# Will this change to a Trainium2 kernel pass its check?

The kernel runs 3 model parts in a row (sdxl, openelm, qwen317) on the 8 cores of one Trainium2 chip. It is written with Tile and Bass and kept as a source tree under src/, which a build step joins into one file. The check builds it, runs it in the instruction-level simulator with the race detector on, and compares the outputs with a reference. The source before the change passes.

## The change

~~~diff
--- a/src/main.py
+++ b/src/main.py
@@ -45,12 +45,12 @@
         stream.go("e_down", "q_down", hold=["rsR"])
         hand_over.run(k)
         e_qkv.exchange(k)
-        hand_over.send_out(k)
-        stream.go("q_gate0", "q_gate1", hold=["kvR"])
-        hand_over.store_out(k)
+        stream.go("q_gate0", hold=["kvR"])
         e_attn.run(k)
         e_ffn.gather(k)
-        stream.go("q_up0", "q_up1", hold=["e_hR"])
+        hand_over.send_out(k)
+        stream.go("q_gate1", "q_up0", "q_up1", hold=["e_hR"])
+        hand_over.store_out(k)
         e_ffn.run(k)
         e_ffn.exchange(k)
         q_intake.run(k)
--- a/src/openelm/ffn.py
+++ b/src/openelm/ffn.py
@@ -45,7 +45,7 @@
     t = k.t
     with section(k, "openelm_ffn") as s:
         s.act.eng.preload_act_table(Act.Silu)
-        warm(s, 12, 3, 1)
+        warm(s, 10, 3, 1)
         clear(s, t["y1R"])
         banks = Banks(s)
         down(s, banks, up(s, banks))
@@ -54,7 +54,7 @@
         s.finished(s.dve, t["e_sil"], t["e_hid"], *k.pair)
 def gather(k):
     t = k.t
-    all_gather(k, [(t["e_hR"][:], t["e_hS"][:].rearrange("p k n -> p (k n)"))])
+    all_gather(k, [(t["e_hR"][:], t["e_hS"][:].rearrange("p k n -> p (k n)"))], block=True)
 def exchange(k):
     t = k.t
     scatter_sums(k, t["e_rsR"], [t["e_rsS0"], t["e_rsS1"]], 4)
--- a/src/openelm/plan.py
+++ b/src/openelm/plan.py
@@ -16,7 +16,7 @@
     ("kvR", 139776, [128, 3, 256], BF16, "e_kv", "e_attn"),
     ("e_hR", 150528, [128, 8, 384], BF16, "e_ag", "e_ffn"),
     ("e_rsR", 156672, [128, 8, 384], BF16, "e_rs", "q_in"),
-    ("y1R", 166912, [128, 8, 384], BF16, "e_ffn", "q_sum"),
+    ("y1R", 61440, [128, 8, 384], BF16, "e_ffn", "q_sum"),
     ("ste", 132352, [128, 32], F32, "e_in", "q_in"),
     ("e_xn", 177152, [128, 384], BF16, "e_in", "e_attn"),
     ("e_hT", 178176, [128, 12, 32], BF16, "e_in", "e_in"),
--- a/src/openelm/qkv.py
+++ b/src/openelm/qkv.py
@@ -62,5 +62,5 @@
 def exchange(k):
     t = k.t
     send(k, [(t["kvR"][:].rearrange("p j (r e) -> p j r e", r=8), t["e_kvS"][:].rearrange("p (j e) -> p j e", j=3), "repeat",
-              "R p j e -> S p j R e", {})], [t["kvR"][:]], block=True)
+              "R p j e -> S p j R e", {})], [t["kvR"][:]])
 
--- a/src/sdxl/attn.py
+++ b/src/sdxl/attn.py
@@ -53,6 +53,7 @@
     def mix(self, i):
         s, t, m = self.s, self.s.k.t, SLOTS[i]
         heads = range(2 * i, 2 * i + m // 64)
+        warm(s, 2, 3, 1)
         for hd in heads:
             s.pe.wait(*self.put[hd])
         mp = s.k.pair[2 + i // 2][:, i % 2, 0:256]
--- a/src/sdxl/cross_kv.py
+++ b/src/sdxl/cross_kv.py
@@ -2,10 +2,17 @@
 from src.common.exchange import all_gather
 from src.common.fold import add_row, halves
 from src.common.order import section
+def spread(s, i, pair):
+    n, lane = add_row(s, pair, s.k.t["rows6"][:, 2 + i, :], alone=True), (s.dve, s.act)[i % 2]
+    lane.wait(s.pe, n)
+    out, src = halves(s.k.t["norm4"][:, i, :]), pair[:, :, 0:320]
+    return lane, lane.did(lane.eng.tensor_copy(out, src) if lane is s.dve else lane.eng.copy(out, src))
 def run(k):
     t = k.t
     with section(k, "cross_kv") as s:
         pe, act, dve = s.pe, s.act, s.dve
+        spread(s, 0, k.pair[0])
+        spread(s, 1, k.pair[1])
         put = []
         for half in range(2):
             ps = k.pair[3][:, half, :].bitcast(BF16).rearrange("p (k n) -> p k n", k=8)
@@ -16,23 +23,20 @@
             lane, out = (act, dve)[half], t["memT"][:, 8 * half:8 * half + 8, :]
             lane.wait(pe, n)
             put.append((lane, lane.did(lane.eng.tensor_copy(out, ps) if half else lane.eng.copy(out, ps))))
+        free = spread(s, 2, k.pair[2])
+        pe.wait(*put[0])
+        pe.wait(*put[1])
+        spread(s, 3, k.pair[3])
+        pe.wait(*free)
         ps = k.pair[2][:, 0, 0:320].rearrange("p (a n) -> p a n", a=2)
         for kk in range(16):
             pe.wait(*put[kk // 8])
             inst = pe.eng.matmul(ps, t["memT"][:, kk, :], t["s_wckv"][:, :, kk, :], start=kk == 0, stop=kk == 15)
-        n = pe.did(inst)
-        act.wait(pe, n)
+        act.wait(pe, pe.did(inst))
         act.did(act.eng.copy(t["ckvS"][:, :], k.pair[2][:, 0, 0:320]))
-        for i in range(4):
-            n, lane = add_row(s, k.pair[i % 2], t["rows6"][:, 2 + i, :], alone=True), (dve, act)[i % 2]
-            lane.wait(pe, n)
-            out, src = halves(t["norm4"][:, i, :]), k.pair[i % 2][:, :, 0:320]
-            n = lane.did(lane.eng.tensor_copy(out, src) if lane is dve else lane.eng.copy(out, src))
-            if i < 2:
-                pe.wait(lane, n)
         s.finished(pe, t["mem"], t["memT"], t["s_wckv"], t["ident"], t["rows6"], t["lanes2"])
-        s.finished(act, t["memT"], t["ckvS"], t["norm4"], k.pair[3], k.pair[2], k.pair[1])
-        s.finished(dve, t["memT"], t["norm4"], k.pair[3], k.pair[0])
+        s.finished(act, t["memT"], t["ckvS"], t["norm4"], k.pair[1], k.pair[2], k.pair[3])
+        s.finished(dve, t["memT"], t["norm4"], k.pair[0], k.pair[2], k.pair[3])
 def exchange(k):
     t = k.t
     all_gather(k, [(t["ckR"][:], t["ckvS"][:, 0:160]), (t["cvR"][:], t["ckvS"][:, 160:320])])
--- a/src/sdxl/ffn.py
+++ b/src/sdxl/ffn.py
@@ -60,7 +60,7 @@
     t = k.t
     with section(k, "sdxl_ffn") as s:
         s.act.eng.preload_act_table(Act.Gelu_apprx_tanh)
-        warm(s, 18, 3, 1)
+        warm(s, 11, 3, 1)
         clear(s, t["y0R"])
         make_orders(s)
         tables.make(s)
--- a/src/sdxl/plan.py
+++ b/src/sdxl/plan.py
@@ -23,7 +23,7 @@
     ("h3Ra", 146432, [128, 8, 320], BF16, "s_ag", "s_ffn"),
     ("h3Rb", 151552, [128, 8, 320], BF16, "s_ag", "s_ffn"),
     ("rsR", 156672, [128, 8, 640], BF16, "s_rs", "e_in"),
-    ("y0R", 166912, [128, 8, 640], BF16, "s_ffn", "e_ag"),
+    ("y0R", 166912, [128, 8, 640], BF16, "s_ffn", "e_ffn"),
     *((f"x{j}", 156672 + 2560 * j, [128, 1280], BF16, "setup", "s_self") for j in range(2)),
     *((f"xn{j}", 161792 + 2560 * j, [128, 1280], BF16, "s_self", "s_self") for j in range(2)),
     ("junk", 146432, [128, 1280], BF16, "s_self", "s_self"),
@@ -56,6 +56,6 @@
     ("hid", 187392, [128, 5, 512], BF16, "s_ffn", "s_ffn"),
     ("gel", 192512, [128, 2, 512], BF16, "s_ffn", "s_ffn"),
     *((f"rsS{m}", 194560 + 2560 * m, [128, 1280], BF16, "s_ffn", "s_rs") for m in range(4)),
-    ("y0", 204800, [128, 640], BF16, "e_in", "e_ag"),
+    ("y0", 204800, [128, 640], BF16, "e_in", "e_ffn"),
 ]
 
~~~

## Review

The change moves the hand-over transfers, changes two block=True orders, moves tile y1R and rewrites cross_kv. What order does src/main.py give to the sections, the stream steps and the hand_over steps before the change?

~~~text
$ cat -n src/main.py | sed -n '1,80p'
1	from src.common import consts, setup
2	from src.common.kernel import Kernel
3	from src.common.order import section
4	from src.common.stream import Stream
5	from src.openelm import attn as e_attn, ffn as e_ffn, hand_over, loads as e_loads, plan as e_plan, qkv as e_qkv, tables
6	from src.qwen317 import ffn as q_ffn, intake as q_intake, loads as q_loads, plan as q_plan
7	from src.sdxl import attn, cross_kv, ffn, loads as s_loads, plan as s_plan, qkv, rows
8	STEPS = ["setup", "s_self", "s_ckv", "s_mix", "s_oproj", "s_cq", "s_rows", "s_ag", "s_ffn", "s_rs", "e_in", "e_kv", "e_attn", "e_ag", "e_ffn", "e_rs",
9	         "q_in", "q_ag", "q_ffn", "q_rs", "q_sum", "end"]
10	ALL8, FOUR = ("core_a", "core_b", "hbm"), ("core_a", "core_b")
11	def input_shard_spec():
12	    spec = {n: (None, FOUR) for n in ("sdxl_w_q", "sdxl_w_k", "sdxl_w_v")}
13	    for n in ("sdxl_w_ck", "sdxl_w_cv", "sdxl_w_gate", "sdxl_w_up", "openelm_w_gate", "openelm_w_up", "qwen317_w_gate", "qwen317_w_up"):
14	        spec[n] = (None, ALL8)
15	    for n in ("sdxl_w_down", "openelm_w_down", "qwen317_w_down"):
16	        spec[n] = (ALL8, None)
17	    return spec | {"sdxl_b_gate": (ALL8,), "sdxl_b_up": (ALL8,)}
18	def tile_stack_sdxl_openelm_qwen317_kernel(tc, ins, outs):
19	    k = Kernel(tc, ins, outs, STEPS)
20	    t = k.t
21	    for table in (consts.REGIONS, s_plan.REGIONS, e_plan.REGIONS, q_plan.REGIONS):
22	        t.place_all(table)
23	    stream = Stream(k, s_loads.loads(k) | e_loads.loads(k) | q_loads.loads(k))
24	    with tc.manual_schedule():
25	        stream.go("x", "qkv")
26	        stream.go("mem", "wo", "wcq")
27	        setup.load_first(k)
28	        with section(k, "constants") as s:
29	            consts.make(s)
30	        qkv.run(k)
31	        qkv.exchange(k)
32	        setup.load(k)
33	        attn.run(k)
34	        attn.exchange(k)
35	        cross_kv.run(k)
36	        cross_kv.exchange(k)
37	        stream.go("wco", "gate", "up", hold=["mixR", "ckR", "cvR"])
38	        rows.run(k)
39	        ffn.gather(k)
40	        setup.burst(k, "small_tables", k.pool, tables.small_loads(k))
41	        stream.go("down", "e_qkv", "e_wo", "e_up", hold=["h3Ra", "h3Rb"])
42	        ffn.run(k)
43	        ffn.exchange(k)
44	        hand_over.finish(k)
45	        stream.go("e_down", "q_down", hold=["rsR"])
46	        hand_over.run(k)
47	        e_qkv.exchange(k)
48	        hand_over.send_out(k)
49	        stream.go("q_gate0", "q_gate1", hold=["kvR"])
50	        hand_over.store_out(k)
51	        e_attn.run(k)
52	        e_ffn.gather(k)
53	        stream.go("q_up0", "q_up1", hold=["e_hR"])
54	        e_ffn.run(k)
55	        e_ffn.exchange(k)
56	        q_intake.run(k)
57	        q_ffn.gather(k)
58	        q_intake.send_out(k)
59	        q_intake.store_out(k)
60	        q_ffn.run(k)
61	        q_ffn.exchange(k)
62	        q_ffn.finish(k)
~~~

The lines gave the order: hand_over.run, e_qkv.exchange, hand_over.send_out, stream step, hand_over.store_out, e_attn.run. How do hand_over.send_out and store_out read y0 and y0R?

~~~text
$ cat -n src/openelm/hand_over.py | sed -n '1,80p'
1	from src.common.kernel import Act
2	from src.common.order import section
3	from src.common.outputs import to_rank_zero
4	from src.openelm import qkv
5	from src.openelm.rows import intake
6	from src.sdxl import ffn
7	def finish(k):
8	    t = k.t
9	    with section(k, "sdxl_sum") as s:
10	        s.act.eng.preload_act_table_set("natural_log_exp_and_others")
11	        ffn.finish(s)
12	        s.finished(s.pe, k.pair[2], t["ident"], t["rsR"], t["identf"], t["permS"], t["resid"], t["lanes2"], t["row_down"])
13	        s.finished(s.act, t["y0"], k.pair[3])
14	        s.finished(s.dve, t["y0"], k.pair[3])
15	def run(k):
16	    t = k.t
17	    with section(k, "sdxl_to_openelm") as s:
18	        n = qkv.project(s, intake(s))
19	        qkv.turn(s, qkv.rotate(s, n))
20	        s.finished(s.pe, *(t[x] for x in ("ident", "pair4", "y0", "e_hT", "e_wq", "e_wkv", "e_rot", "e_xn", "ste")), *k.pair)
21	        s.finished(s.act, *(t[x] for x in ("e_xn", "ste", "epsc", "e_q5")), *k.pair)
22	        s.finished(s.dve, *(t[x] for x in ("e_xn", "ste", "vecs1", "e_hT", "resid", "e_q5", "e_rot", "e_sq", "e_tmp", "e_tab", "e_qT")), *k.pair)
23	        s.finished(s.pool, *(t[x] for x in ("e_q5", "e_tmp", "e_tab")))
24	def send_out(k):
25	    to_rank_zero(k, "y0", k.t["y0R"], k.t["y0"])
26	def store_out(k):
27	    t = k.t
28	    out = k.outs[0].rearrange("(h r u) (c f) -> c h u r f", h=2, r=8, c=2)
29	    for c in range(2):
30	        for h in range(2):
31	            rows = slice(64 * c + 32 * h, 64 * c + 32 * h + 32)
32	            k.sp.dma_start(out=out[c, h, :, 1:8], in_=t["y0R"][rows, 1:8])
33	            k.sp.dma_start(out=out[c, h, :, 0], in_=t["y0"][rows])
~~~

How does src/common/exchange.py build send, all_gather and the block option?

~~~text
$ cat -n src/common/exchange.py | sed -n '1,80p'
1	from src.common.peers import arms, route
2	ALL = [list(range(8))]
3	def send(k, sends, acquire, block=False):
4	    with k.tc.collective(replica_groups=ALL, shared_outs=acquire, sems=1) as cc:
5	        (recv,) = cc.sems
6	        inc = 0
7	        for dst, src, kind, pattern, sizes in sends:
8	            inc += cc.remote_dma_broadcast_einops(dst, src, remote_sem=recv, sizes=sizes or None, **{kind: pattern})
9	        cc.wait_inc(recv, inc, acquire=acquire, block_collective=block)
10	def all_gather(k, pairs, block=False, apart=False):
11	    if apart:
12	        with k.tc.collective(replica_groups=ALL, shared_outs=[dst for dst, _ in pairs], sems=len(pairs)) as cc:
13	            counts = [cc.remote_dma_broadcast_einops(dst, src, remote_sem=recv, repeat="R p f -> S p R f") for recv, (dst, src) in zip(cc.sems, pairs)]
14	            for recv, count, (dst, _) in zip(cc.sems, counts, pairs):
15	                cc.wait_inc(recv, count, acquire=[dst])
16	        return
17	    send(k, [(dst, src, "repeat", "R p f -> S p R f", {}) for dst, src in pairs], [dst for dst, _ in pairs], block)
18	def scatter_sums(k, dst, tiles, parts):
19	    rows = 16 * parts
20	    sends = [(dst[rows * m:rows * m + rows].rearrange_multi_partition("(c t) r f -> c t r f", c=parts), src[:], "rearrange",
21	              "R (S t) (c f) -> S c t R f", dict(c=parts)) for m, src in enumerate(tiles)]
22	    send(k, sends, [dst[:]])
23	def to_sibling(k, name, pairs):
24	    with k.tc.collective(replica_groups=ALL, shared_outs=[dst[:] for dst, _ in pairs], sems=len(pairs), stream=name) as cc:
25	        for rank, arm in arms(k):
26	            keywords, engines = route(arm, rank, rank ^ 1)
27	            for recv, (dst, src) in zip(cc.sems, pairs):
28	                cc.remote_dma(dst[:], src[:], remote_sem=recv, **keywords)
29	            for recv, (dst, _) in zip(cc.sems, pairs):
30	                cc.wait_inc(recv, engines, acquire=[dst[:]])
~~~

send_out calls to_rank_zero with y0R and y0, and send passes block to wait_inc as block_collective on one semaphore. Which collective, semaphore and acquire does to_rank_zero use?

~~~text
$ cat -n src/common/outputs.py | sed -n '1,60p'
1	from src.common.exchange import ALL
2	from src.common.peers import arms, route
3	def clear(s, *buffers):
4	    for buffer in buffers:
5	        s.pool.did(s.pool.eng.memset(buffer[:], 0.0))
6	    s.finished(s.pool, *buffers)
7	def to_rank_zero(k, name, dst, src):
8	    with k.tc.collective(replica_groups=ALL, shared_outs=[dst[:]], sems=1, stream=name) as cc:
9	        (recv,) = cc.sems
10	        for rank, arm in arms(k):
11	            if rank:
12	                cc.remote_dma(dst[:, rank, :], src[:], remote_sem=recv, **route(arm, rank, 0)[0])
13	            else:
14	                cc.wait_entry_barrier(synchronizes=[])
15	                cc.wait_inc(recv, sum(route(arm, 0, r)[1] for r in range(1, 8)), acquire=[dst[:]])
~~~

How does src/common/stream.py issue a step and what does its hold argument do?

~~~text
$ cat -n src/common/stream.py | sed -n '1,80p'
1	RING = 6
2	def tiles(w, p=128):
3	    return w.rearrange("(k p) n -> p k n", p=p)
4	def runs(w, groups, tiles):
5	    return w.rearrange("(g p j) n -> p g j n", g=groups, j=tiles)
6	class Stream:
7	    def __init__(self, k, loads):
8	        self.k, self.loads, self.i = k, loads, 0
9	        self.sems = [k.tc.alloc_semaphore(f"stream{i}") for i in range(RING)]
10	    def issue(self, done, steps):
11	        sp, counts = self.k.sp, [0] * RING
12	        for step in steps:
13	            for tensor, part, source in self.loads[step]:
14	                r = self.i % RING
15	                if counts[r]:
16	                    sp.wait_ge(self.sems[r], counts[r])
17	                sp.dma_start(out=part, in_=source).then_inc(self.sems[r], 16)
18	                counts[r] += 16
19	                done.setdefault((self.sems[r], counts[r]), []).append(tensor[:])
20	                self.i += 1
21	        return self.sems[r], counts[r]
22	    def go(self, *steps, hold=()):
23	        k, done = self.k, {}
24	        with k.tc.tile_critical(name="stream_" + steps[0], done=done):
25	            for name in hold:
26	                k.sp.keepalive_nop([k.sp.lower_ap(k.t[name][:])])
27	            last = self.issue(done, steps)
28	            done[last].extend(k.t[name][:] for name in hold)
~~~

Which tiles does src/openelm/plan.py place, at which offsets and between which steps, next to the new place 61440 of y1R?

~~~text
$ cat -n src/openelm/plan.py | sed -n '1,80p'
1	from src.common.arena import F32, BF16
2	REGIONS = [
3	    ("e_wq", 25600, [128, 12, 768], BF16, "s_ag", "e_in"),
4	    ("e_wkv", 44032, [128, 2, 12, 192], BF16, "s_ag", "e_in"),
5	    ("e_wo", 53248, [128, 6, 1536], BF16, "s_ag", "e_attn"),
6	    ("e_wg", 71680, [128, 12, 448], BF16, "s_ag", "e_ffn"),
7	    ("e_wu", 82432, [128, 12, 448], BF16, "s_ag", "e_ffn"),
8	    ("e_wdn", 93184, [112, 4, 1536], BF16, "s_rs", "e_ffn"),
9	    ("e_tab", 207360, [96, 4, 5, 32], F32, "s_ffn", "e_in"),
10	    ("e_mask", 209920, [128, 256], BF16, "s_ffn", "e_attn"),
11	    ("permE", 210432, [128, 128], BF16, "setup", "q_in"),
12	    ("e_cs", 210688, [96, 2, 32], BF16, "s_ag", "s_ffn"),
13	    ("e_g", 210816, [96, 2, 64], BF16, "s_ag", "s_ffn"),
14	    ("e_iq", 211072, [128, 1], F32, "s_ag", "s_ffn"),
15	    ("e_ik", 206080, [128, 256], BF16, "s_ffn", "s_ffn"),
16	    ("kvR", 139776, [128, 3, 256], BF16, "e_kv", "e_attn"),
17	    ("e_hR", 150528, [128, 8, 384], BF16, "e_ag", "e_ffn"),
18	    ("e_rsR", 156672, [128, 8, 384], BF16, "e_rs", "q_in"),
19	    ("y1R", 166912, [128, 8, 384], BF16, "e_ffn", "q_sum"),
20	    ("ste", 132352, [128, 32], F32, "e_in", "q_in"),
21	    ("e_xn", 177152, [128, 384], BF16, "e_in", "e_attn"),
22	    ("e_hT", 178176, [128, 12, 32], BF16, "e_in", "e_in"),
23	    ("e_q5", 179200, [96, 5, 64], F32, "e_in", "e_in"),
24	    ("e_tmp", 180480, [96, 4, 5, 32], F32, "e_in", "e_in"),
25	    ("e_rot", 183040, [96, 6, 64], BF16, "e_in", "e_in"),
26	    ("e_kvS", 183808, [128, 96], BF16, "e_in", "e_kv"),
27	    ("e_qT", 184064, [64, 3, 128], BF16, "e_in", "e_attn"),
28	    ("e_v", 184832, [128, 3, 2, 64], BF16, "e_attn", "e_attn"),
29	    ("e_P", 185600, [128, 3, 256], BF16, "e_attn", "e_attn"),
30	    ("e_sq", 187392, [96, 5, 64], F32, "e_in", "e_in"),
31	    ("e_PT", 187392, [128, 3, 2, 128], BF16, "e_attn", "e_attn"),
32	    ("e_mT", 188928, [128, 6, 32], BF16, "e_attn", "e_attn"),
33	    ("e_hS", 189440, [128, 12, 32], BF16, "e_attn", "e_ag"),
34	    ("e_hid", 190208, [112, 4, 256], BF16, "e_ffn", "e_ffn"),
35	    ("e_sil", 192512, [112, 2, 256], BF16, "e_ffn", "e_ffn"),
36	    *((f"e_rsS{m}", 194560 + 3072 * m, [128, 1536], BF16, "e_ffn", "e_rs") for m in range(2)),
37	    ("y1", 200704, [128, 384], BF16, "q_in", "q_ag"),
38	]
~~~

Which tiles of src/sdxl/plan.py lie at 61440 to 67584 and at 166912 to 177152?

~~~text
$ cat -n src/sdxl/plan.py | sed -n '1,80p'
1	from src.common.arena import F32, BF16
2	REGIONS = [
3	    ("s_wq", 0, [128, 10, 320], BF16, "setup", "s_self"),
4	    ("s_wk", 6400, [128, 10, 320], BF16, "setup", "s_self"),
5	    ("s_wv", 12800, [128, 10, 320], BF16, "setup", "s_self"),
6	    ("s_wckv", 19200, [128, 2, 16, 160], BF16, "setup", "s_ckv"),
7	    ("s_wo", 29440, [128, 12, 1280], BF16, "setup", "s_oproj"),
8	    ("s_wcq", 60160, [128, 10, 1280], BF16, "setup", "s_cq"),
9	    ("s_wco", 85760, [128, 10, 1280], BF16, "setup", "s_rows"),
10	    ("s_wg", 0, [128, 10, 640], BF16, "s_mix", "s_ffn"),
11	    ("s_wu", 12800, [128, 10, 640], BF16, "s_mix", "s_ffn"),
12	    ("s_wdn", 111360, [128, 5, 1280], BF16, "s_mix", "s_ffn"),
13	    ("permS", 130304, [128, 128], BF16, "setup", "e_in"),
14	    ("stl", 132352, [128, 20], F32, "s_rows", "s_rows"),
15	    ("resid", 133376, [128, 640], F32, "s_oproj", "end"),
16	    ("rows6", 166912, [2, 6, 640], BF16, "setup", "s_rows"),
17	    ("row_down", 135936, [2, 640], BF16, "setup", "e_in"),
18	    ("norm4", 161792, [128, 4, 640], BF16, "s_ckv", "s_rows"),
19	    ("xg", 199680, [128, 640], F32, "s_rows", "s_rows"),
20	    ("mixR", 139776, [128, 3, 256], BF16, "s_ckv", "s_rows"),
21	    ("ckR", 141312, [128, 8, 160], BF16, "s_ckv", "s_rows"),
22	    ("cvR", 143872, [128, 8, 160], BF16, "s_ckv", "s_rows"),
23	    ("h3Ra", 146432, [128, 8, 320], BF16, "s_ag", "s_ffn"),
24	    ("h3Rb", 151552, [128, 8, 320], BF16, "s_ag", "s_ffn"),
25	    ("rsR", 156672, [128, 8, 640], BF16, "s_rs", "e_in"),
26	    ("y0R", 166912, [128, 8, 640], BF16, "s_ffn", "e_ag"),
27	    *((f"x{j}", 156672 + 2560 * j, [128, 1280], BF16, "setup", "s_self") for j in range(2)),
28	    *((f"xn{j}", 161792 + 2560 * j, [128, 1280], BF16, "s_self", "s_self") for j in range(2)),
29	    ("junk", 146432, [128, 1280], BF16, "s_self", "s_self"),
30	    ("st1", 132608, [128, 64], F32, "s_self", "s_self"),
31	    ("st2", 132864, [128, 30], F32, "s_self", "s_self"),
32	    ("hT", 177152, [128, 10, 256], BF16, "s_self", "s_self"),
33	    ("qT", 187392, [128, 3, 256], BF16, "s_self", "s_self"),
34	    ("kTo", 188928, [128, 3, 256], BF16, "s_self", "s_self"),
35	    ("kTr", 190464, [128, 3, 256], BF16, "s_self", "s_self"),
36	    ("vo", 192000, [128, 2, 320], BF16, "s_self", "s_self"),
37	    ("vr", 193280, [128, 2, 320], BF16, "s_self", "s_self"),
38	    ("P", 194560, [128, 4, 512], BF16, "s_self", "s_self"),
39	    ("PT", 198656, [128, 2, 4, 256], BF16, "s_self", "s_self"),
40	    ("mixS", 202752, [128, 8, 3, 32], BF16, "setup", "s_ckv"),
41	    ("xr", 204800, [128, 640], BF16, "setup", "s_oproj"),
42	    ("mem", 111360, [128, 2048], BF16, "setup", "s_ckv"),
43	    ("memT", 115456, [128, 16, 128], BF16, "s_ckv", "s_ckv"),
44	    ("ckvS", 146432, [128, 320], BF16, "s_ckv", "s_ckv"),
45	    ("ckT", 179712, [128, 10, 128], BF16, "s_rows", "s_rows"),
46	    ("c_xn", 182272, [128, 640], BF16, "s_rows", "s_rows"),
47	    ("h2T", 183552, [128, 10, 64], BF16, "s_rows", "s_rows"),
48	    ("cq", 184832, [128, 640], BF16, "s_rows", "s_rows"),
49	    ("cqT", 186112, [128, 10, 64], BF16, "s_rows", "s_rows"),
50	    ("cmT", 187392, [128, 10, 64], BF16, "s_rows", "s_rows"),
51	    ("cP", 194560, [128, 10, 128], BF16, "s_rows", "s_rows"),
52	    ("cPT", 197120, [128, 10, 128], BF16, "s_rows", "s_rows"),
53	    ("stc", 132864, [128, 32], F32, "s_rows", "s_rows"),
54	    ("f_xn", 177152, [128, 640], BF16, "s_rows", "s_rows"),
55	    ("h3S", 178432, [128, 10, 64], BF16, "s_rows", "s_ag"),
56	    ("hid", 187392, [128, 5, 512], BF16, "s_ffn", "s_ffn"),
57	    ("gel", 192512, [128, 2, 512], BF16, "s_ffn", "s_ffn"),
58	    *((f"rsS{m}", 194560 + 2560 * m, [128, 1280], BF16, "s_ffn", "s_rs") for m in range(4)),
59	    ("y0", 204800, [128, 640], BF16, "e_in", "e_ag"),
60	]
~~~

Which tiles of src/qwen317/plan.py lie at 61440 to 67584 and at 166912 to 177152?

~~~text
$ cat -n src/qwen317/plan.py | sed -n '1,80p'
1	from src.common.arena import F32, BF16
2	REGIONS = [
3	    ("q_wg", 0, [128, 16, 768], BF16, "s_rs", "q_ffn"),
4	    ("q_wu", 24576, [128, 16, 768], BF16, "e_kv", "q_ffn"),
5	    ("q_wdn", 105472, [128, 6, 2048], BF16, "s_rs", "q_ffn"),
6	    ("pickQ", 211136, [128, 64], F32, "s_ffn", "q_sum"),
7	    ("q_hR", 147456, [128, 8, 192], BF16, "q_ag", "q_ffn"),
8	    ("q_rsR", 156672, [64, 8, 512], BF16, "q_rs", "q_sum"),
9	    ("y2R", 53248, [128, 4, 512], BF16, "q_sum", "end"),
10	    ("q_xn", 177152, [128, 512], BF16, "q_in", "q_in"),
11	    ("q_hS", 178176, [128, 12, 16], BF16, "q_in", "q_ag"),
12	    ("q_hT", 179200, [128, 16, 128], BF16, "q_ffn", "q_ffn"),
13	    ("q_sil", 183296, [128, 2, 384], BF16, "q_ffn", "q_ffn"),
14	    ("q_hn", 184832, [128, 768], BF16, "q_ffn", "q_ffn"),
15	    ("q_hid", 187392, [128, 6, 128], BF16, "q_ffn", "q_ffn"),
16	    *((f"q_rsS{n}", 194560 + 1024 * n, [128, 512], BF16, "q_ffn", "q_rs") for n in range(4)),
17	    ("y2", 201728, [64, 512], BF16, "q_sum", "end"),
18	]
~~~

By the plans, e_wo (53248 plus 6*1536*2 = 18432, ending at 71680) stays to e_attn, and the new y1R (61440 plus 6144, ending at 67584) starts at e_ffn; y2R ends at 57344 and q_wu at 49152. What does src/sdxl/cross_kv.py issue before the change, on which banks and with which waits?

~~~text
$ cat -n src/sdxl/cross_kv.py | sed -n '1,50p'
1	from src.common.arena import BF16
2	from src.common.exchange import all_gather
3	from src.common.fold import add_row, halves
4	from src.common.order import section
5	def run(k):
6	    t = k.t
7	    with section(k, "cross_kv") as s:
8	        pe, act, dve = s.pe, s.act, s.dve
9	        put = []
10	        for half in range(2):
11	            ps = k.pair[3][:, half, :].bitcast(BF16).rearrange("p (k n) -> p k n", k=8)
12	            for i in range(8):
13	                kk = 8 * half + i
14	                inst = pe.eng.transpose(ps[:, i, :], t["mem"][:, 128 * kk:128 * kk + 128], t["ident"][:, :])
15	            n = pe.did(inst)
16	            lane, out = (act, dve)[half], t["memT"][:, 8 * half:8 * half + 8, :]
17	            lane.wait(pe, n)
18	            put.append((lane, lane.did(lane.eng.tensor_copy(out, ps) if half else lane.eng.copy(out, ps))))
19	        ps = k.pair[2][:, 0, 0:320].rearrange("p (a n) -> p a n", a=2)
20	        for kk in range(16):
21	            pe.wait(*put[kk // 8])
22	            inst = pe.eng.matmul(ps, t["memT"][:, kk, :], t["s_wckv"][:, :, kk, :], start=kk == 0, stop=kk == 15)
23	        n = pe.did(inst)
24	        act.wait(pe, n)
25	        act.did(act.eng.copy(t["ckvS"][:, :], k.pair[2][:, 0, 0:320]))
26	        for i in range(4):
27	            n, lane = add_row(s, k.pair[i % 2], t["rows6"][:, 2 + i, :], alone=True), (dve, act)[i % 2]
28	            lane.wait(pe, n)
29	            out, src = halves(t["norm4"][:, i, :]), k.pair[i % 2][:, :, 0:320]
30	            n = lane.did(lane.eng.tensor_copy(out, src) if lane is dve else lane.eng.copy(out, src))
31	            if i < 2:
32	                pe.wait(lane, n)
33	        s.finished(pe, t["mem"], t["memT"], t["s_wckv"], t["ident"], t["rows6"], t["lanes2"])
34	        s.finished(act, t["memT"], t["ckvS"], t["norm4"], k.pair[3], k.pair[2], k.pair[1])
35	        s.finished(dve, t["memT"], t["norm4"], k.pair[3], k.pair[0])
36	def exchange(k):
37	    t = k.t
38	    all_gather(k, [(t["ckR"][:], t["ckvS"][:, 0:160]), (t["cvR"][:], t["ckvS"][:, 160:320])])
~~~

In cross_kv the spreads use all four pairs. What do add_row and halves in src/common/fold.py issue and return, and does alone=True start and stop the accumulation?

~~~text
$ cat -n src/common/fold.py | sed -n '1,70p'
1	from src.common.arena import BF16
2	from src.common.kernel import Act, Alu
3	from src.common.warm import warm
4	EPS_LN, EPS_RMS = 1e-5, 1e-6
5	def halves(ap):
6	    return ap.rearrange("p (a n) -> p a n", a=2)
7	def start_from(s, pair, resid, ident, bias):
8	    for b in range(2):
9	        s.pe.eng.matmul(pair[:, b, 0:320], ident[:, :], resid[:, 320 * b:320 * b + 320], start=True, stop=False)
10	    add_row(s, pair, bias)
11	def add_row(s, pair, row, alone=False):
12	    for b in range(2):
13	        inst = s.pe.eng.matmul(pair[:, b, 0:320], s.k.t["lanes2"][:, :], row[:, 320 * b:320 * b + 320], start=alone, stop=alone)
14	    return s.pe.did(inst)
15	def project(s, pair, lhs, w, steps, first=True):
16	    pe = s.pe
17	    for i in steps:
18	        for b in range(2):
19	            for c in range(2):
20	                col = 640 * c + 320 * b
21	                inst = pe.eng.matmul(pair[64 * c:64 * c + 64, b, 0:320], lhs(i), w(i)[:, col:col + 320],
22	                                     start=first and i == steps[0], stop=i == steps[-1])
23	    return pe.did(inst)
24	def layer_norm(s, pair, n, gain, bias, xg, xn, st, small, spare):
25	    k, pe, act, dve = s.k, s.pe, s.act, s.dve
26	    bn, mom, tot = st[:, 0:12].rearrange("p (a b) -> p a b", b=6), st[:, 12:14], st[:, 14:18]
27	    warm(s, 5, *spare)
28	    dve.wait(pe, n)
29	    for b in range(2):
30	        m = dve.did(dve.eng.bn_stats(out=bn[:, b, :], in_=pair[:, b, 0:320]))
31	    dve.wait(dve, m)
32	    dve.wait(dve, dve.did(dve.eng.bn_aggr(out=mom, in_=bn)))
33	    m = dve.did(dve.eng.scalar_tensor_tensor(out=mom[:, 1:2], in0=mom[:, 0:1], scalar=mom[:, 0:1], in1=mom[:, 1:2], op0=Alu.mult, op1=Alu.add))
34	    pe.wait(dve, m)
35	    m = pe.did(pe.eng.matmul(small[:, 0:2], k.t["pair2"][:, :], mom, start=True, stop=True))
36	    warm(s, 6, *spare)
37	    dve.wait(pe, m)
38	    dve.wait(dve, dve.did(dve.eng.tensor_copy(tot[:, 0:2], small[:, 0:2])))
39	    m = dve.did(dve.eng.scalar_tensor_tensor(out=tot[:, 2:3], in0=tot[:, 0:1], scalar=tot[:, 0:1], in1=tot[:, 1:2], op0=Alu.mult, op1=Alu.subtract))
40	    act.wait(dve, m)
41	    r = tot[:, 3:4]
42	    act.wait(act, act.did(act.eng.activation(r, tot[:, 2:3], Act.Ln, scale=-1.0, bias=k.eps[EPS_LN])))
43	    a = act.did(act.eng.activation(r, r, Act.Exp, scale=-0.5))
44	    dve.wait(dve, dve.did(dve.eng.scalar_tensor_tensor(out=halves(xg[:]), in0=pair[:, :, 0:320], scalar=tot[:, 0:1], in1=halves(gain), op0=Alu.subtract, op1=Alu.mult)))
45	    dve.wait(act, a)
46	    return dve.did(dve.eng.scalar_tensor_tensor(out=xn[:], in0=xg[:], scalar=r, in1=bias, op0=Alu.mult, op1=Alu.add))
47	def turn(s, xn, n, out, bank):
48	    k, pe, dve = s.k, s.pe, s.dve
49	    ps = bank.bitcast(BF16)[:, 0:640].rearrange("p (j n) -> p j n", j=5)
50	    pe.wait(dve, n)
51	    for j in range(5):
52	        inst = pe.eng.transpose(ps[:, j, :], xn[:, 128 * j:128 * j + 128], k.t["ident"][:, :])
53	    dve.wait(pe, pe.did(inst))
54	    return dve.did(dve.eng.tensor_copy(out[:].rearrange("p (c j) n -> p j c n", c=2), ps.rearrange("p j (c n) -> p j c n", c=2)))
~~~

How does src/common/arena.py place the tiles at each step, and what does it refuse?

~~~text
$ cat -n src/common/arena.py | sed -n '1,70p'
1	from concourse import mybir
2	F32, BF16 = mybir.dt.float32, mybir.dt.bfloat16
3	SLAB = 212480
4	SIZE = {F32: 4, BF16: 2}
5	class Arena:
6	    def __init__(self, nc, steps):
7	        self.nc, self.steps, self.regions, self.at = nc, steps, [], {}
8	        slab = nc.alloc_sbuf_tensor("arena", [128, SLAB // 4], F32)
9	        self.base = nc.lookup_mloc(slab).addr
10	        self.pair = [nc.alloc_psum_tensor(f"pair{i}", [128, 2, 512], F32) for i in range(4)]
11	    def place(self, name, offset, shape, dtype, first, last):
12	        size = SIZE[dtype]
13	        for n in shape[1:]:
14	            size *= n
15	        a, b = self.steps.index(first), self.steps.index(last)
16	        assert a <= b and name not in self.at, f"{name}: {first} comes after {last}, or a name used twice"
17	        assert offset % 32 == 0 and offset + size <= SLAB, f"{name}: [{offset}, {offset + size}) does not fit"
18	        for other, lo, hi, c, d in self.regions:
19	            clash = offset < hi and lo < offset + size and a <= d and c <= b
20	            assert not clash, f"{name} and {other} share bytes while both are live"
21	        self.regions.append((name, offset, offset + size, a, b))
22	        self.at[name] = self.nc.alloc_sbuf_tensor_at(name, list(shape), dtype, offset=self.base + offset)
23	    def place_all(self, table):
24	        for row in table:
25	            self.place(*row)
26	    def __getitem__(self, name):
27	        return self.at[name]
~~~

Arena.place refuses byte clashes of inclusive step ranges, and the plans show none for the new rows. Section entry waits and semaphore resets stayed unread and likely hold. Does the changed kernel pass?

## Verdict

1. The change reorders transfers, drops one blocking wait and adds another, moves y1R, prolongs y0R and y0, and rewrites cross_kv.
2. Memory: y1R at 61440 to 67584 starts at e_ffn; e_wo, ending at 71680, stops at e_attn; y2R ends at 57344. y0R ends at 177152, and y1R has left those bytes. Arena.place lines 18 to 20 check this.
3. cross_kv: pair[3] is rewritten after PE waits for put[0] and put[1]; pair[2] after PE waits for free, the DVE copy. Pairs 0 and 1 are written once. The finished lists carry DVE for pair[2] and act for pair[3].
4. Deadlock, the heaviest risk: each core sends e_hS before its blocking wait, and y0 comes after it. SP waits for e_hR, then for y0R; neither arrival needs a later SP load in the lines read. No cycle appears.
5. Open: section entry waits and the reset of stream semaphores were not read; they likely hold. The kernel likely passes.

Forecast: passes.

## The check

~~~text
tile_stack_sdxl_openelm_qwen317.py: 35 modules, 1490 lines
Relative error of output 0 in the simulator: 4.828e-03
Relative error of output 1 in the simulator: 6.177e-03
Relative error of output 2 in the simulator: 7.318e-03
1 passed
~~~

## What the pass rests on

The check passed, with relative errors 4.828e-03, 6.177e-03 and 7.318e-03, so the changed kernel passes. Does the pass rest on the PE wait for free in src/sdxl/cross_kv.py, behind which the key and value product overwrites pair[2] half 0?

In src/sdxl/cross_kv.py, spread(s, 2, k.pair[2]) writes pair[2] on PE and copies both halves to norm4 on DVE; free names that copy. PE then writes the key and value product into pair[2] half 0. The waits for put[0] and put[1] cover only earlier copies, since put[1] precedes the spread copy on DVE. Without pe.wait(*free) nothing orders the first product matmul behind the DVE read of pair[2], and the race detector should report a write against that read.

~~~diff
--- a/src/sdxl/cross_kv.py
+++ b/src/sdxl/cross_kv.py
@@ -27,7 +27,6 @@
         pe.wait(*put[0])
         pe.wait(*put[1])
         spread(s, 3, k.pair[3])
-        pe.wait(*free)
         ps = k.pair[2][:, 0, 0:320].rearrange("p (a n) -> p a n", a=2)
         for kk in range(16):
             pe.wait(*put[kk // 8])
~~~

Data race: the race detector should raise RaceCondition on pair2 in section cross_kv, between the DVE copy of spread 2, which reads the bank, and the PE matmul that writes half 0.

~~~text
tile_stack_sdxl_openelm_qwen317.py: 35 modules, 1489 lines
E   concourse.bass_interp.WorkerRaceCondition: Worker process crashed during simulation: 1 (exit code 1), 2 (exit code 1), 3 (exit code 1), 4 (exit code 1), 5 (exit code 1), 6 (exit code 1), 7 (exit code 1), 8 (exit code 1)
E   Worker 1 raised bass_rust.PsumBankConflict: PSUM bank conflict (core 0): DVE READ(pair2) and the earlier PE WRITE(pair2) both use PSUM bank 4, partitions 0-31, and nothing orders them: the earlier instruction is PE instruction #250 and engine DVE is only synchronized with PE instructions through #246. Two engines may not access one 2048-byte PSUM bank within the same 32-partition quadrant at the same time, reads included and whether or not their bytes overlap (here partitions 0-127 on PE and 0-127 on DVE): the bank is one single-ported RAM per partition and the hardware does not arbitrate. On trn2 the NEFF runs to completion and NRT reports TRAINIUM_NC_ERROR_TYPE_PSUM_COLLISION (NRT_EXEC_COMPLETED_WITH_ERR, code 1004), a colliding read can return corrupted data and a colliding Activation or DVE write is mostly dropped; measured for every pairing of a PE write, an Activation read or write and a DVE read or write in one block, clean across quadrants and across banks. Order the two with a semaphore wait, or put them on different banks. (neuron-cc's scheduler fences such pairs, in a 
E   Prior Instruction I-1816 :  PE Matmult out=[dt.float32@pair2_set:[[1024, 128], [1, 320]]] in=[dt.bfloat16@timed_kernel/s_wckv_114_set+160:[[5120, 128], [2560, 2], [1, 160]], dt.bfloat16@timed_kernel/memT_153_set+128:[[2048, 128], [1, 128]]] start_tensor_calc=False stop_tensor_calc=False tile_size=(128, 128) tile_position=(0, 0)  layer=timed_kernel
E   Current Instruction I-1808 : DVE TensorCopy wait:S[lane_pe]>=43 out=[dt.bfloat16@timed_kernel/norm4_126_set+1280:[[2560, 128], [1, 640]]] in=[dt.float32@pair2_set:[[1024, 128], [512, 2], [1, 320]]]  update:S[lane_dve]++1 layer=timed_kernel
E   Prior WRITE AP: PhysicalAccessPattern(ap=[[1024, 128], [1, 320]], offset=0, dtype=dt.float32, dynamic_ap_info=None, memref='pair2', memsetref='pair2_set', shape_register=None, bass_ap=None)
E   Current READ AP: PhysicalAccessPattern(ap=[[1024, 128], [512, 2], [1, 320]], offset=0, dtype=dt.float32, dynamic_ap_info=None, memref='pair2', memsetref='pair2_set', shape_register=None, bass_ap=None)
E   Prior Instruction Traceback:
E     File "test_sim_stack_sdxl_openelm_qwen317.py", line 1161, in test_tile_stack_sdxl_openelm_qwen317
E       _rtest()
E     File "test_sim_stack_sdxl_openelm_qwen317.py", line 867, in test_tile_stack_sdxl_openelm_qwen317
E       _ret = tile_stack_sdxl_openelm_qwen317_kernel(tc, ins, outs)
E     File "src/main.py:35, in tile_stack_sdxl_openelm_qwen317_kernel
E       sdxl_cross_kv__run(k)
E     File "src/sdxl/cross_kv.py:33, in sdxl_cross_kv__run
E       inst = pe.eng.matmul(ps, t["memT"][:, kk, :], t["s_wckv"][:, :, kk, :], start=kk == 0, stop=kk == 15)
E   Current Instruction Traceback:
E     File "test_sim_stack_sdxl_openelm_qwen317.py", line 1161, in test_tile_stack_sdxl_openelm_qwen317
E       _rtest()
E     File "test_sim_stack_sdxl_openelm_qwen317.py", line 867, in test_tile_stack_sdxl_openelm_qwen317
E       _ret = tile_stack_sdxl_openelm_qwen317_kernel(tc, ins, outs)
E     File "src/main.py:35, in tile_stack_sdxl_openelm_qwen317_kernel
E       sdxl_cross_kv__run(k)
E     File "src/sdxl/cross_kv.py:26, in sdxl_cross_kv__run
E       free = sdxl_cross_kv__spread(s, 2, k.pair[2])
E     File "src/sdxl/cross_kv.py:9, in sdxl_cross_kv__spread
E       return lane, lane.did(lane.eng.tensor_copy(out, src) if lane is s.dve else lane.eng.copy(out, src))
E   (The other workers' errors are in this exception's `raised`, and on stderr.)
1 failed
~~~

## Why

In src/sdxl/cross_kv.py, spread(s, 2, k.pair[2]) writes pair2 on PE, and DVE copies columns 0 to 319 of both halves to norm4. pe.wait(*free), on semaphore lane_dve, holds the key and value product in half 0 behind that copy. The changed kernel passed; with that wait alone deleted it failed on pair2, PSUM bank 4. These runs do not isolate the moved y0 transfer, the changed blocking waits or y1R's new place.

The try's forecast slipped on the report: it named RaceCondition and a write against the read, but worker 1 raised PsumBankConflict, for the DVE read against the earlier PE write.

In cross_kv, before the change and in the version that passed, PE overwrote a pair read by a norm4 copy only after waiting for that copy; without that wait on pair2 the run failed.

Read before the verdict: src/main.py:1-80, src/openelm/hand_over.py:1-80, src/common/exchange.py:1-80, src/common/outputs.py:1-60, src/common/stream.py:1-80, src/openelm/plan.py:1-80, src/sdxl/plan.py:1-80, src/qwen317/plan.py:1-80, src/sdxl/cross_kv.py:1-50, src/common/fold.py:1-70, src/common/arena.py:1-70.
